# Will this change to a Trainium2 kernel pass its check?

The kernel runs 3 model parts in a row (siglip, confl, internlm) on the 8 cores of one Trainium2 chip. It is written with Tile and Bass and kept as a source tree under src/, which a build step joins into one file. The check builds it, runs it in the instruction-level simulator with the race detector on, and compares the outputs with a reference. The source before the change passes.

## The change

~~~diff
--- a/src/common/outputs.py
+++ b/src/common/outputs.py
@@ -16,9 +16,9 @@
     for rank, _ in arms(eng):
         if rank == 0:
             eng.wait_ge(sem, COUNT * sends)
-def send_blocks(nc, s, every, src, sem):
-    part = src.rearrange_multi_partition("(q i) w -> q i w", i=16)
-    nc.gpsimd.remote_dma_broadcast_einops(every, part, remote_sem=sem, local_sem=s.sent, repeat="R q i w -> S (R i) q w")
+def send_columns(nc, s, every, src, sem):
+    for rank, to in arms(nc.gpsimd):
+        nc.gpsimd.remote_dma(every[:, rank, :], src, remote_sem=sem, local_sem=s.sent0, pid=to.pnc, routing_id=to.rid, dma_engine_mask=ENGINES)
 def store(eng, out, full, here=True):
     view = lambda t: t.rearrange("(r p) c -> p r c", p=128)
     eng.dma_start(out=view(out), in_=view(full), cond=here)
--- a/src/common/plan.py
+++ b/src/common/plan.py
@@ -40,7 +40,7 @@
     yield chain(68288, 70336, ("inverse", BF, 128, 3, 128))
     yield chain(67776, 86272, ("it1", F, 128, 256), ("it2", F, 128, 128), ("rot", F, 128, 128), ("prod", F, 128, 256), ("vT", BF, 128, 128),
                 ("vN", BF, 128, 128), ("qI", BF, 128, 128, 2), ("sT", F, 128, 256), ("im", F, 128, 4), ("isum", F, 128, 8),
-                ("iP", F, 128, 2, 128), ("iPb", BF, 128, 2, 128), ("idiag", BF, 128, 2, 128), ("iPT", BF, 128, 128, 2), ("mixI", BF, 128, 256))
+                ("iP", F, 128, 2, 128), ("iPb", BF, 128, 2, 128), ("idiag", BF, 128, 2, 128), ("iPT", BF, 128, 128, 2), ("mixI", BF, 128, 2, 2, 64), ("y2o", BF, 128, 256))
 def weights():
     yield chain(86272, 94464, ("normS", BF, 128, 2, 288), ("normL", BF, 128, 10, 256))
     yield chain(94880, 128480, ("sw_qkv", BF, 128, 3, 9, 144), ("sw_o", BF, 128, 2, 1152), ("sw_up", BF, 128, 9, 538), ("sw_down", BF, 128, 5, 1152))
@@ -50,7 +50,7 @@
     yield chain(128480, 175584, ("cw_f1up", BF, 128, 8, 512), ("cw_f1down", BF, 128, 4, 1024), ("cw_qkv", BF, 128, 3, 8, 128), ("cw_o", BF, 128, 1, 1024),
                 ("cw_pw1", BF, 128, 2, 8, 128), ("cw_pw2", BF, 128, 1, 1024), ("cw_f2up", BF, 128, 8, 512), ("cw_f2down", BF, 128, 4, 1024))
     yield chain(128480, 144864, ("iw_qkv", BF, 128, 16, 512))
-    yield chain(144864, 153056, ("iw_o", BF, 128, 2, 2048))
+    yield chain(144864, 153056, ("iw_o", BF, 128, 16, 256))
     yield chain(175584, SLAB, ("kTc", BF, 128, 128, 128))
     yield chain(191968, 208352, ("rowT", BF, 1, 2048), ("sg_qkv", BF, 128, 3, 9, 144))
     yield chain(175584, 191968, ("rowC", BF, 1, 4096))
--- a/src/common/sems.py
+++ b/src/common/sems.py
@@ -3,7 +3,7 @@
 vec_in1 vec_in2 vec_in3 qk_pe qk_dve qk_act v_pe
 v_act v_dve res_pe h1_act h1_dve vec_in cst_dve vec_pe vec_dve rot_pe rot_dve
 rot_act tab_pe tab_dve norm_in row_in glu_pe glu_act glu_dve cv_pe cv_dve cv_tr
-cv_act sent sent0 norm_in2 kt_pe kt_act il_pe il_dve il_act il_sq fold_dve il_fold
+cv_act sent sent0 norm_in2 y2_pe y2_act kt_pe kt_act il_pe il_dve il_act il_sq fold_dve il_fold
 fold_pe fold_w fold_k hand_pe y_dve""".split()
 HALVES = ["own_pe", "own_dve", "own_act", "res_in"]
 REMOTE = ["gat0", "gat1", "sct00", "sct01", "sct10", "sct11", "conv", "yout0", "yout1", "yout2", "last", "free", "hello"]
--- a/src/common/split.py
+++ b/src/common/split.py
@@ -1,7 +1,7 @@
 ALL = ("core_a", "core_b", "hbm")
 COLS = """siglip_w_q siglip_w_k siglip_w_v siglip_w_up confl_w_f1up confl_w_q confl_w_k confl_w_v confl_taps
-confl_w_f2up internlm_w_q internlm_w_k internlm_w_v""".split()
-ROWS = """siglip_w_o siglip_w_down confl_w_f1down confl_w_o confl_w_pw2 confl_w_f2down internlm_w_o""".split()
+confl_w_f2up internlm_w_q internlm_w_k internlm_w_v internlm_w_o""".split()
+ROWS = """siglip_w_o siglip_w_down confl_w_f1down confl_w_o confl_w_pw2 confl_w_f2down""".split()
 VECS = """siglip_b_q siglip_b_k siglip_b_v siglip_b_up confl_b_f1up confl_b_q confl_b_k confl_b_v confl_g_dw
 confl_b_dw confl_b_f2up""".split()
 CACHE = ["internlm_k_past", "internlm_v_past"]
--- a/src/confl/plan.py
+++ b/src/confl/plan.py
@@ -19,13 +19,15 @@
 def load_first(nc, a, stream, ins):
     for i, n, k in ((F1UP, "f1up", 8), (F1DOWN, "f1down", 4)):
         stream.load(nc.sync, i, a[f"cw_{n}"][:, :, :], rows(ins[f"confl_w_{n}"], k))
-def load(nc, a, stream, ins):
+def load(nc, a, stream, ins, which):
     g = lambda n: ins[f"confl_{n}"]
     put = lambda i, out, in_: stream.load(nc.sync, i, out, in_)
-    for i, n in enumerate("qkv"):
-        put(WQ + i, a["cw_qkv"][:, i, :, :], rows(g(f"w_{n}"), 8))
-    put(WO, a["cw_o"][:, :, :], rows(g("w_o"), 1))
-    put(PW2, a["cw_pw2"][:, :, :], rows(g("w_pw2"), 1))
+    if which == WQ:
+        for i, n in enumerate("qkv"):
+            put(WQ + i, a["cw_qkv"][:, i, :, :], rows(g(f"w_{n}"), 8))
+    else:
+        name = {WO: "o", PW2: "pw2"}[which]
+        put(which, a[f"cw_{name}"][:, :, :], rows(g(f"w_{name}"), 1))
 def load_rows(nc, a, stream, ins):
     for n, (i, k) in ROW.items():
         stream.load(nc.scalar, i, a["brow"][:, k, 0:256], ins[f"confl_{n}"].rearrange("(g w) -> g w", g=4))
@@ -38,13 +40,13 @@
 def norm_rows(nc, s, ins, rows):
     for i, n in enumerate(NORM):
         for j in range(2):
-            nc.scalar.dma_start(out=rows[2 * i + j, :], in_=ins["confl_" + ("g_", "b_")[j] + n]).then_inc(s.row_in, 16)
+            nc.gpsimd.dma_start(out=rows[2 * i + j, :], in_=ins["confl_" + ("g_", "b_")[j] + n]).then_inc(s.row_in, 16)
 def norms(nc, a, s, rows):
     nc.sync.wait_ge(s.row_in, 160)
     for g in range(4):
         src = rows[:, 256 * g : 256 * g + 256].unsqueeze(0).broadcast_to([32, 10, 256])
         nc.sync.dma_start(out=a["normL"][32 * g : 32 * g + 32, :, :], in_=src).then_inc(s.norm_in2, 16)
-def load_last(nc, a, stream, ins, which):
+def load_last(eng, a, stream, ins, which):
     name, k = ("f2up", 8) if which == F2UP else ("f2down", 4)
-    stream.load(nc.sync, which, a[f"cw_{name}"][:, :, :], rows(ins[f"confl_w_{name}"], k))
+    stream.load(eng, which, a[f"cw_{name}"][:, :, :], rows(ins[f"confl_w_{name}"], k))
 
--- a/src/internlm/mix.py
+++ b/src/internlm/mix.py
@@ -1,51 +1,55 @@
 from src.common import exchange, outputs
 from src.common.exchange import ARRIVE
+from src.common.warm import warm
 from src.internlm import plan
 from src.internlm.config import B
+BANKS = (7, 4)
+OUT = 0
+def residual(nc, a, s):
+    nc.tensor.wait_ge(s.y_dve, 3)
+    nc.tensor.matmul(a.f32(6, 256), a["perm"][:, :], a["y1_1"][:, :], start=True, stop=True).then_inc(s.y2_pe, 1)
+    nc.scalar.wait_ge(s.y2_pe, 1)
+    nc.scalar.copy(a["y2"][:, :], a.f32(6, 256)).then_inc(s.y2_act, 1)
+def columns(a):
+    return a["recv1"][:, 0:1, 0:256]
+def scatter(nc, a, s):
+    nc.gpsimd.wait_ge(s.y2_act, 1)
+    exchange.scatter(nc, s, columns(a), a["y2"][:, :].unsqueeze(1), s.free)
 def values(nc, a, s, stream):
-    t, ps = nc.tensor, a.f32(7, 256)
-    out = ps.rearrange("p (g b) -> p b g", g=2)
+    t, n = nc.tensor, B // 2
     t.wait_ge(s.il_dve, 6)
     t.wait_ge(s.il_act, 3)
-    t.matmul(ps, a["vN"][:, :], a["idiag"][:, :, :].rearrange("p g b -> p (g b)"), start=True, stop=False, skip_group_check=True)
-    for b in range(B):
-        part, c = divmod(b, plan.VB)
-        if b % plan.KB == 0 and b // plan.KB in plan.VAL:
-            t.wait_ge(*stream.at(plan.VAL[b // plan.KB]))
-        x = t.matmul(out[:, b, :], a[f"v{part}"][:, c, :], a["iPT"][:, b, :], start=False, stop=b == B - 1, skip_group_check=True)
+    for half, bank in enumerate(BANKS):
+        ps, mine = a.f32(bank, 2 * n), slice(half * n, half * n + n)
+        out = ps.rearrange("p (g b) -> p b g", g=2)
+        t.matmul(ps.rearrange("p (g b) -> p g b", g=2), a["vN"][:, :], a["idiag"][:, :, mine], start=True, stop=False, skip_group_check=True)
+        for b in range(B)[mine]:
+            part, c = divmod(b, plan.VB)
+            if b % plan.KB == 0 and b // plan.KB in plan.VAL:
+                t.wait_ge(*stream.at(plan.VAL[b // plan.KB]))
+            x = t.matmul(out[:, b - half * n, :], a[f"v{part}"][:, c, :], a["iPT"][:, b, :], start=False, stop=b % n == n - 1, skip_group_check=True)
+        x.then_inc(s.il_pe, 1)
+        nc.vector.wait_ge(s.il_pe, 10 + half)
+        nc.vector.tensor_copy(a["mixI"][:, half, :, :], ps.rearrange("p (g b) -> p g b", g=2)).then_inc(s.il_dve, 1)
+def gather(nc, a, s):
+    nc.gpsimd.wait_ge(s.il_dve, 8)
+    exchange.gather(nc, s, a["hall0"][:, :, 0:256], a["mixI"][:, :, :, :].rearrange("p z g b -> p (z g b)"), s.gat[0])
+def project(nc, a, s, stream, arrived):
+    t, ps = nc.tensor, a.f32(OUT, 256)
+    t.wait_ge(*stream.at(plan.WO))
+    t.wait_ge(s.free, ARRIVE)
+    t.matmul(ps, a["ident"][:, :], columns(a)[:, 0, :], start=True, stop=False, skip_group_check=True)
+    warm(nc, a, 10, 1)
+    t.wait_ge(s.gat[0], ARRIVE * arrived)
+    for k in range(16):
+        r, g = divmod(k, 2)
+        for half in range(2):
+            lo = half * 128 + g * 64
+            rows = slice(half * 64, half * 64 + 64)
+            x = t.matmul(ps[rows, :], a["hall0"][:, r, lo : lo + 64], a["iw_o"][:, k, :], start=False, stop=k == 15, skip_group_check=True)
     x.then_inc(s.il_pe, 1)
-    nc.vector.wait_ge(s.il_pe, 10)
-    nc.vector.tensor_copy(a["mixI"][:, :], ps).then_inc(s.il_dve, 1)
-def project(nc, a, s, stream):
-    t, part = nc.tensor, flat(a["part1"])
-    t.wait_ge(*stream.at(plan.WO))
-    t.wait_ge(s.il_dve, 7)
-    for n, bank in enumerate((0, 1, 2, 3)):
-        cols = slice(n * 512, n * 512 + 512)
-        for g in range(2):
-            x = t.matmul(a.f32(bank), a["mixI"][:, g * 128 : g * 128 + 128], a["iw_o"][:, g, cols], start=g == 0, stop=g == 1)
-        x.then_inc(s.il_pe, 1)
-        eng, sem, count = ((nc.scalar, s.il_act, 5), (nc.vector, s.il_dve, 8))[n % 2]
-        eng.wait_ge(s.il_pe, 11 + n)
-        (eng.tensor_copy if n % 2 else eng.copy)(part[:, cols], a.f32(bank)).then_inc(sem, 1)
-        nc.gpsimd.wait_ge(sem, count + n // 2)
-        exchange.scatter(nc, s, flat(a["recv1"])[:, cols].unsqueeze(1), part[:, cols].unsqueeze(1), arrival(s, n)[0])
-def arrival(s, n):
-    sem, rounds = ((s.sct[1][0], 7), (s.sct[1][1], 7), (s.conv, 2), (s.free, 1))[n]
-    return sem, ARRIVE * rounds
-def flat(t):
-    return t.rearrange("p u f -> p (u f)")[:, 0:2048]
-def collect(nc, a, s):
-    t, ps, recv, y2 = nc.tensor, a.f32(6, 256), flat(a["recv1"]), a["y2"]
-    t.matmul(ps, a["perm"][:, :], a["y1_1"][:, :], start=True, stop=False, skip_group_check=True)
-    for g in range(4):
-        rows = slice(32 * g, 32 * g + 32)
-        t.wait_ge(*arrival(s, g))
-        for z in range(2):
-            x = t.matmul(ps[rows, :], a["sel"][:, z, :], recv[:, (2 * g + z) * 256 : (2 * g + z) * 256 + 256], start=False, stop=z == 1, skip_group_check=True)
-        x.then_inc(s.il_pe, 1)
-        nc.vector.wait_ge(s.il_pe, 15 + g)
-        nc.vector.tensor_copy(y2[rows, :], ps[rows, :]).then_inc(s.il_dve, 1)
-        nc.gpsimd.wait_ge(s.il_dve, 10 + g)
-        outputs.send_blocks(nc, s, a["y2all"][:, 2 * g : 2 * g + 2, :], y2[rows, :], s.last)
+    nc.vector.wait_ge(s.il_pe, 12)
+    nc.vector.tensor_copy(a["y2o"][:, :], ps).then_inc(s.il_dve, 1)
+    nc.gpsimd.wait_ge(s.il_dve, 9)
+    outputs.send_columns(nc, s, a["y2all"], a["y2o"][:, :], s.last)
 
--- a/src/internlm/plan.py
+++ b/src/internlm/plan.py
@@ -8,21 +8,21 @@
         vec.add(f"ilm_g{t}", ins["internlm_g_a"][1024 * t : 1024 * t + 1024], 8)
     for n in ("cos", "sin"):
         row.add(n, ins[f"internlm_{n}"][0, :], starts=(0, 64))
-def keys(nc, a, stream, ins, chunks):
+def keys(eng, a, stream, ins, chunks):
     src = ins["internlm_k_past"].rearrange("(c b) k (q r) e -> c (b k q) (r e)", b=KB, q=KQ)
     for c in chunks:
-        stream.load(nc.sync, KEY[c], a["kTc"][:, KB * c : KB * c + KB, :].rearrange("p b e -> p (b e)"), src[c, :, :])
-def values(nc, a, stream, ins, first, end):
+        stream.load(eng, KEY[c], a["kTc"][:, KB * c : KB * c + KB, :].rearrange("p b e -> p (b e)"), src[c, :, :])
+def values(eng, a, stream, ins, first, end):
     src = ins["internlm_v_past"].rearrange("b k s e -> s (b k) e")
     c, lo = divmod(KB * first, VB)
     n = KB * (end - first)
-    stream.load(nc.sync, VAL[first], a[f"v{c}"][:, lo : lo + n, :], src[:, KB * first : KB * end, :])
-def weights(nc, a, stream, ins, which):
+    stream.load(eng, VAL[first], a[f"v{c}"][:, lo : lo + n, :], src[:, KB * first : KB * end, :])
+def weights(eng, a, stream, ins, which):
     for i in which:
         w, lo = ins[f"internlm_w_{'qkv'[i]}"], (0, 256, 384)[i]
         for t in range(2):
             out = a["iw_qkv"][:, 8 * t : 8 * t + 8, lo : lo + w.shape[1]]
-            stream.load(nc.sync, W[2 * i + t], out, w[1024 * t : 1024 * t + 1024, :].rearrange("(p c) n -> p c n", c=8))
-def last(nc, a, stream, ins):
-    stream.load(nc.sync, WO, a["iw_o"][:, :, :], ins["internlm_w_o"].rearrange("(g p) n -> p g n", p=128))
+            stream.load(eng, W[2 * i + t], out, w[1024 * t : 1024 * t + 1024, :].rearrange("(p c) n -> p c n", c=8))
+def last(eng, a, stream, ins):
+    stream.load(eng, WO, a["iw_o"][:, :, :], ins["internlm_w_o"].rearrange("(k p) n -> p k n", p=128))
 
--- a/src/prologue.py
+++ b/src/prologue.py
@@ -19,56 +19,43 @@
     vectors.load(nc.sync, vt, a["rowT"], s.vec_in3)
     vectors.load(nc.sync, vc, a["rowC"], s.vec_in2, slice(-cplan.PIDS))
     vectors.load(nc.scalar, vc, a["rowC"], s.vec_in2, slice(-cplan.PIDS, None))
+    here = nc.sync.partition_id() < 1
     nc.tensor.wait_ge(s.con_dve, 1)
     ps = a.f32(7, vs.w)
     vectors.columns(nc, a, vs, a["rowS"], ps, (s.vec_in, 16 * splan.FIRST), s.vec_pe, slice(0, 18))
     nc.vector.wait_ge(s.vec_pe, 1)
     nc.vector.tensor_copy(a["biasA"][:, :], ps[:, 0:9])
     nc.vector.tensor_copy(a["gainA"][:, :], ps[:, 9:18]).then_inc(s.col_dve, 1)
-    return pid
-def small(nc, a, s, stream, ins):
+    return pid, here
+def small(nc, a, s, stream, ins, rows):
     for eng in (nc.scalar, nc.gpsimd):
         eng.wait_ge(s.gat[1], ARRIVE)
     splan.load_norm(nc, a, s, ins)
+    cplan.norm_rows(nc, s, ins, rows)
     splan.load_rows(nc, a, stream, ins)
     cplan.load_rows(nc, a, stream, ins)
-def weights(nc, a, s, stream, ins):
-    nc.sync.wait_ge(s.gat[1], ARRIVE)
+def bulk(nc, a, s, stream, ins, rows):
+    wait = lambda sem, n: nc.sync.wait_ge(sem, ARRIVE * n)
+    keys = lambda *r: iplan.keys(nc.sync, a, stream, ins, range(*r))
+    wait(s.gat[1], 1)
     splan.load_rest(nc, a, s, stream, ins)
     cplan.load_first(nc, a, stream, ins)
-def later(nc, a, s, stream, ins, rows):
-    wait = lambda sem, n: nc.sync.wait_ge(sem, ARRIVE * n)
-    keys = lambda *r: iplan.keys(nc, a, stream, ins, range(*r))
-    values = lambda *r: iplan.values(nc, a, stream, ins, *r)
-    weights = lambda *r: iplan.weights(nc, a, stream, ins, range(*r))
+    cplan.norms(nc, a, s, rows)
     nc.sync.wait_ge(s.vec_pe, 4)
     wait(s.gat[1], 2)
-    cplan.norms(nc, a, s, rows)
-    cplan.load(nc, a, stream, ins)
+    cplan.load(nc, a, stream, ins, cplan.WQ)
     wait(s.sct[0][1], 2)
     keys(0, 3)
+    cplan.load(nc, a, stream, ins, cplan.WO)
     wait(s.sct[1][1], 2)
     keys(3, 5)
+    cplan.load(nc, a, stream, ins, cplan.PW2)
     wait(s.sct[0][1], 3)
     keys(5, 6)
     wait(s.gat[1], 4)
-    cplan.load_last(nc, a, stream, ins, cplan.F2UP)
-    values(0, 2)
+    iplan.weights(nc.sync, a, stream, ins, range(3))
+    iplan.values(nc.sync, a, stream, ins, 0, 2)
     keys(6, 7)
-    wait(s.gat[1], 5)
-    weights(1, 3)
-    keys(7, 8)
-    wait(s.conv, 1)
-    weights(1)
-    wait(s.sct[1][1], 5)
-    cplan.load_last(nc, a, stream, ins, cplan.F2DOWN)
-    wait(s.sct[1][1], 6)
-    iplan.last(nc, a, stream, ins)
-    values(2, 3)
-    values(3, 4)
-    wait(s.gat[1], 7)
-    values(4, 6)
-    values(6, 8)
 def columns(nc, a, s, vs, vt, vc):
     ps = a.f32(7, vs.w)
     nc.tensor.wait_ge(s.col_dve, 1)
--- a/src/schedule.py
+++ b/src/schedule.py
@@ -10,6 +10,7 @@
 from src.confl import plan as cplan
 from src.confl import qkv as cqkv
 from src.internlm import keys, mix, scores, spread
+from src.internlm import plan as iplan
 from src.internlm import qkv as iqkv
 from src.siglip import attn as sattn
 from src.siglip import chain as schain
@@ -17,7 +18,8 @@
 from src.siglip import start
 ACT = mybir.ActivationFunctionType
 BF = mybir.dt.bfloat16
-def blocks(nc, a, s, stream, ins, pid, vs, vc, full, norms):
+def blocks(nc, a, s, stream, ins, pid, vs, vc, full):
+    act = nc.scalar
     S, C = (lambda n: a["vecS"][:, vs.col[n] :]), (lambda n: a["vecC"][:, vc.col[n] :])
     C1 = lambda n: C(n)[:, 0:1]
     key = lambda c: keys.chunk(nc, a, s, stream, c, (4, 7))
@@ -28,7 +30,6 @@
     keep = lambda h, k: own.save(nc, a, s, h, k, 256)
     sattn.run(nc, a, s, stream)
     table(nc, a, ACT.Gelu_apprx_tanh, 0)
-    cplan.norm_rows(nc, s, ins, norms)
     warm(nc, a, 5, 4)
     schain.settle(nc, a, s, 0)
     own.launch(nc, a, s, 0, 0, 288)
@@ -39,7 +40,6 @@
     warm(nc, a, 7, 4)
     up_bias = a["vecS"][:, vs.col["b_up"] : vs.col["b_up"] + 4], S("b_up_t")
     sff.up(nc, a, s, stream, 0, up_bias, {})
-    cplan.load_gated(nc, a, s, ins, pid)
     tables.loaded(nc, s, stream)
     tables.expand(nc, a, s, stream, a["taps"])
     cqkv.clear(nc, a, s)
@@ -72,6 +72,7 @@
     cqkv.project(nc, a, s, stream, 1, 4, C1)
     table(nc, a, ACT.Exp, 2)
     cqkv.rotate(nc, a, s, 1)
+    cplan.load_gated(nc, a, s, ins, pid)
     keep(1, 2)
     outputs.send(nc, s, s.yout0, *((full[0], a[f"y0_{h}"][:, :], h) for h in range(2)))
     attn.run(nc, a, s, stream, 8, 4, (32, 28, 4), 3)
@@ -89,6 +90,9 @@
     warm(nc, a, 5, 2)
     conv.glu(nc, a, s, stream, 0, 5, C1)
     warm(nc, a, 4, 2)
+    act.wait_ge(s.gat[1], ARRIVE * 5)
+    cplan.load_last(act, a, stream, ins, cplan.F2UP)
+    iplan.keys(act, a, stream, ins, (7,))
     conv.glu(nc, a, s, stream, 1, 5, C1)
     table(nc, a, ACT.Silu, 4)
     nc.tensor.wait_ge(s.kt_act, 6)
@@ -99,10 +103,14 @@
     for h in range(2):
         own.seed(nc, a, s, h, 4, 256)
     nc.tensor.wait_ge(s.kt_act, 10)
+    act.wait_ge(s.conv, ARRIVE)
+    cplan.load_last(act, a, stream, ins, cplan.F2DOWN)
     conv.norm(nc, a, s, C1)
     for j, h in enumerate((1, 0)):
         conv.project(nc, a, s, stream, h, (40 + 4 * j, 32 + 2 * j, 8 + 2 * j), {})
     nc.tensor.wait_ge(s.cv_dve, 4)
+    act.wait_ge(s.sct[1][1], ARRIVE * 5)
+    iplan.last(act, a, stream, ins)
     for h in (1, 0):
         got(h, 4, 1.0, True)
         go(h, 4, 3)
@@ -118,7 +126,10 @@
     up2(0, 1, {})
     down2(0, 1, {})
     own.seed(nc, a, s, 1, 5, 256)
-    up2(1, 0, {3: lambda: got(1, 5, 0.5, True)})
+    up2(1, 0, {2: lambda: got(1, 5, 0.5, True)})
+    act.wait_ge(s.sct[1][1], ARRIVE * 6)
+    for c in (2, 3):
+        iplan.values(act, a, stream, ins, c, c + 1)
     def last_norm():
         own.average(nc, a, s, 1, 5)
         chain.final(nc, a, s, 1, 5)
@@ -129,9 +140,14 @@
     rest = []
     down2(1, 0, {0: last_norm, 2: last_spread}, rest)
     spread.launch(nc, a, s)
-    nc.gpsimd.wait_ge(s.gat[1], 112)
+    mix.residual(nc, a, s)
+    nc.gpsimd.wait_ge(s.gat[1], ARRIVE * 7)
     for send in rest:
         send()
+    mix.scatter(nc, a, s)
+    act.wait_ge(s.gat[1], ARRIVE * 7)
+    for c in (4, 6):
+        iplan.values(act, a, stream, ins, c, c + 2)
     key(7)
     warm(nc, a, 20, 0)
 def tail(nc, a, s, full):
@@ -142,11 +158,8 @@
     scores.cached(nc, a, s, lambda: (own.seed(nc, a, s, 0, 5, 256), own.total(nc, a, s, 0, 5, 256)))
     scores.softmax(nc, a, s, lambda: own.add(nc, a, s, 0, 5, 256, 0.5))
     own.rows(nc, a, s, 0, own.place(a, 0, 5, 256))
-    outputs.arrived(nc.sync, s.yout0, 2)
-    nc.sync.wait_ge(s.il_pe, 8)
-    nc.sync.nop().then_inc(s.fin, 1)
-    outputs.arrived(nc.sync, s.yout1, 1)
-    nc.sync.nop().then_inc(s.fin1, 1)
+    outputs.arrived(nc.scalar, s.yout1, 1)
+    nc.scalar.nop().then_inc(s.fin1, 1)
     own.average(nc, a, s, 0, 5)
     chain.final(nc, a, s, 0, 5)
 def run(tc, ins, outs):
@@ -162,27 +175,27 @@
     norms = nc.dram_tensor("norms", [10, 1024], BF)
     done = {(s.fin, 1): [full[0][:, :]], (s.fin1, 1): [full[2][:, :]], (s.fin3, 1): [full[1][:, :]], (s.fin2, 1): a.listed(None, range(8)) + [norms[:, :]]}
     with tc.tile_critical(name="layers", done=done):
-        pid = prologue.first(nc, a, s, stream, ins, vs, vc, vt)
+        pid, here = prologue.first(nc, a, s, stream, ins, vs, vc, vt)
         start.run(nc, a, s, stream, a["vecS"][:, vs.col["b_q"] :], lambda: prologue.columns(nc, a, s, vs, vt, vc),
-                  lambda: prologue.small(nc, a, s, stream, ins))
-        prologue.weights(nc, a, s, stream, ins)
-        prologue.later(nc, a, s, stream, ins, norms[:, :])
-        blocks(nc, a, s, stream, ins, pid, vs, vc, full, norms[:, :])
+                  lambda: prologue.small(nc, a, s, stream, ins, norms[:, :]))
+        prologue.bulk(nc, a, s, stream, ins, norms[:, :])
+        blocks(nc, a, s, stream, ins, pid, vs, vc, full)
         tail(nc, a, s, full)
-        mix.values(nc, a, s, stream)
-        mix.project(nc, a, s, stream)
         nc.gpsimd.wait_ge(s.y_dve, 4)
         outputs.send(nc, s, s.yout2, (full[1], a["y1_0"][:, :], 0))
-        mix.collect(nc, a, s)
-        outputs.arrived(nc.sync, s.yout2, 1)
-        nc.sync.nop().then_inc(s.fin3, 1)
-        nc.gpsimd.wait_ge(s.sent, 16 * (1 + 24 + 14 + 4 + 4))
-        nc.gpsimd.wait_ge(s.sent0, outputs.ENGINES.bit_count() * 4)
+        mix.values(nc, a, s, stream)
+        outputs.arrived(nc.scalar, s.yout2, 1)
+        nc.scalar.nop().then_inc(s.fin3, 1)
+        mix.gather(nc, a, s)
+        mix.project(nc, a, s, stream, 7)
+        outputs.arrived(nc.sync, s.yout0, 2)
+        nc.sync.nop().then_inc(s.fin, 1)
+        nc.gpsimd.wait_ge(s.sent, 16 * (1 + 24 + 15 + 1))
+        nc.gpsimd.wait_ge(s.sent0, outputs.ENGINES.bit_count() * 5)
         nc.gpsimd.wait_ge(s.hello, 16)
-        nc.gpsimd.wait_ge(s.last, 16 * 4)
+        outputs.arrived(nc.gpsimd, s.last, 1)
         nc.gpsimd.nop().then_inc(s.fin2, 1)
-    here = nc.sync.partition_id() < 1
     for i in (0, 2, 1):
         outputs.store(nc.sync, rows[i], full[i], here)
-    nc.sync.dma_start(out=outs[2][:, :], in_=a["y2all"][:, :, :].rearrange("p q w -> p (q w)"))
+    nc.sync.dma_start(out=outs[2][:, :], in_=a["y2all"][:, :, :].rearrange("p q w -> p (q w)"), cond=here)
 
~~~

## Review

Nothing has been printed yet except the change itself, which moves the InternLM output projection from a row split with four scatters to a column split with a gather. In which order do blocks, tail and run in src/schedule.py issue their phases, and what stands ahead of the moved loads on the scalar and gpsimd engines?

~~~text
$ cat -n src/schedule.py | sed -n '18,97p'
18	ACT = mybir.ActivationFunctionType
19	BF = mybir.dt.bfloat16
20	def blocks(nc, a, s, stream, ins, pid, vs, vc, full, norms):
21	    S, C = (lambda n: a["vecS"][:, vs.col[n] :]), (lambda n: a["vecC"][:, vc.col[n] :])
22	    C1 = lambda n: C(n)[:, 0:1]
23	    key = lambda c: keys.chunk(nc, a, s, stream, c, (4, 7))
24	    got = lambda h, k, factor, seeded=False: chain.collect(nc, a, s, h, k, factor, seeded)
25	    take = lambda h: chain.handover(nc, a, s, h, 1, 288)
26	    go = lambda h, k, n: chain.settle(nc, a, s, h, k, n)
27	    out = lambda h, k: own.launch(nc, a, s, h, k, 256)
28	    keep = lambda h, k: own.save(nc, a, s, h, k, 256)
29	    sattn.run(nc, a, s, stream)
30	    table(nc, a, ACT.Gelu_apprx_tanh, 0)
31	    cplan.norm_rows(nc, s, ins, norms)
32	    warm(nc, a, 5, 4)
33	    schain.settle(nc, a, s, 0)
34	    own.launch(nc, a, s, 0, 0, 288)
35	    schain.collect(nc, a, s, 1)
36	    warm(nc, a, 4, 4)
37	    schain.settle(nc, a, s, 1)
38	    own.launch(nc, a, s, 1, 0, 288)
39	    warm(nc, a, 7, 4)
40	    up_bias = a["vecS"][:, vs.col["b_up"] : vs.col["b_up"] + 4], S("b_up_t")
41	    sff.up(nc, a, s, stream, 0, up_bias, {})
42	    cplan.load_gated(nc, a, s, ins, pid)
43	    tables.loaded(nc, s, stream)
44	    tables.expand(nc, a, s, stream, a["taps"])
45	    cqkv.clear(nc, a, s)
46	    sff.down(nc, a, s, stream, 0, {})
47	    sff.up(nc, a, s, stream, 1, up_bias, {3: lambda: take(0), 4: lambda: go(0, 1, 0)})
48	    sff.down(nc, a, s, stream, 1, {1: lambda: out(0, 1)})
49	    table(nc, a, ACT.Silu, 1)
50	    tables.turn(nc, a, s)
51	    warm(nc, a, 3, 4)
52	    up1 = lambda h, hooks: ff.up(nc, a, s, stream, h, "f1", 10 + 4 * h, 3, C("b_f1up"), cplan.F1UP, hooks)
53	    down1 = lambda h, hooks: ff.down(nc, a, s, stream, h, "f1", 10 + 4 * h, (24 + 4 * h, 20 + 4 * h, 4), cplan.F1DOWN, hooks)
54	    up1(0, {2: lambda: take(1), 3: lambda: go(1, 1, 0)})
55	    down1(0, {0: lambda: out(1, 1)})
56	    nc.tensor.wait_ge(s.tab_dve, 3)
57	    key(0)
58	    nc.tensor.wait_ge(s.up_act, 14)
59	    up1(1, {2: lambda: got(0, 2, 0.5), 3: lambda: go(0, 2, 1)})
60	    down1(1, {})
61	    nc.gpsimd.wait_ge(s.sct[1][1], ARRIVE * 3)
62	    out(0, 2)
63	    own.seed(nc, a, s, 1, 2, 256)
64	    key(1)
65	    got(1, 2, 0.5, True)
66	    go(1, 2, 1)
67	    nc.tensor.wait_ge(s.kt_act, 4)
68	    cqkv.project(nc, a, s, stream, 0, 4, C1)
69	    out(1, 2)
70	    cqkv.rotate(nc, a, s, 0)
71	    warm(nc, a, 12, 5)
72	    cqkv.project(nc, a, s, stream, 1, 4, C1)
73	    table(nc, a, ACT.Exp, 2)
74	    cqkv.rotate(nc, a, s, 1)
75	    keep(1, 2)
76	    outputs.send(nc, s, s.yout0, *((full[0], a[f"y0_{h}"][:, :], h) for h in range(2)))
77	    attn.run(nc, a, s, stream, 8, 4, (32, 28, 4), 3)
78	    table(nc, a, ACT.Sigmoid, 3)
79	    go(0, 3, 2)
80	    out(0, 3)
81	    key(2)
82	    keep(0, 3)
83	    got(1, 3, 1.0, True)
84	    go(1, 3, 2)
85	    out(1, 3)
86	    keep(1, 3)
87	    for b in range(4):
88	        mlp.free(nc, s, b)
89	    warm(nc, a, 5, 2)
90	    conv.glu(nc, a, s, stream, 0, 5, C1)
91	    warm(nc, a, 4, 2)
92	    conv.glu(nc, a, s, stream, 1, 5, C1)
93	    table(nc, a, ACT.Silu, 4)
94	    nc.tensor.wait_ge(s.kt_act, 6)
95	    conv.taps(nc, a, s)
96	    iqkv.angles(nc, a)
97	    for c in (3, 4):
~~~

The part of blocks up to line 97 is printed; the remaining lines hold the rest of blocks, tail and run. Which phases and waits follow line 97 in src/schedule.py?

~~~text
$ cat -n src/schedule.py | sed -n '98,175p'
98	        keys.chunk(nc, a, s, stream, c, (2, 3))
99	    for h in range(2):
100	        own.seed(nc, a, s, h, 4, 256)
101	    nc.tensor.wait_ge(s.kt_act, 10)
102	    conv.norm(nc, a, s, C1)
103	    for j, h in enumerate((1, 0)):
104	        conv.project(nc, a, s, stream, h, (40 + 4 * j, 32 + 2 * j, 8 + 2 * j), {})
105	    nc.tensor.wait_ge(s.cv_dve, 4)
106	    for h in (1, 0):
107	        got(h, 4, 1.0, True)
108	        go(h, 4, 3)
109	        out(h, 4)
110	        for c in (5, 6) if h else ():
111	            key(c)
112	        keep(h, 4)
113	    warm(nc, a, 5, 2)
114	    up2 = lambda j, h, hooks: ff.up(nc, a, s, stream, h, "f2", 18 + 4 * j, 6, C("b_f2up"), cplan.F2UP, hooks)
115	    down2 = lambda j, h, hooks, later=None: ff.down(nc, a, s, stream, h, "f2", 18 + 4 * j, (48 + 4 * j, 36 + 4 * j, 12), cplan.F2DOWN, hooks, later)
116	    for t in range(2):
117	        iqkv.fold(nc, a, s, stream, C(f"ilm_g{t}"), t)
118	    up2(0, 1, {})
119	    down2(0, 1, {})
120	    own.seed(nc, a, s, 1, 5, 256)
121	    up2(1, 0, {3: lambda: got(1, 5, 0.5, True)})
122	    def last_norm():
123	        own.average(nc, a, s, 1, 5)
124	        chain.final(nc, a, s, 1, 5)
125	        spread.square(nc, a, s)
126	    def last_spread():
127	        spread.average(nc, a, s, 13)
128	        spread.normalize(nc, a, s)
129	    rest = []
130	    down2(1, 0, {0: last_norm, 2: last_spread}, rest)
131	    spread.launch(nc, a, s)
132	    nc.gpsimd.wait_ge(s.gat[1], 112)
133	    for send in rest:
134	        send()
135	    key(7)
136	    warm(nc, a, 20, 0)
137	def tail(nc, a, s, full):
138	    outputs.send(nc, s, s.yout1, (full[2], a["y1_1"][:, :], 0))
139	    table(nc, a, ACT.Exp, 5)
140	    iqkv.project(nc, a, s, 7)
141	    iqkv.rotate(nc, a, s)
142	    scores.cached(nc, a, s, lambda: (own.seed(nc, a, s, 0, 5, 256), own.total(nc, a, s, 0, 5, 256)))
143	    scores.softmax(nc, a, s, lambda: own.add(nc, a, s, 0, 5, 256, 0.5))
144	    own.rows(nc, a, s, 0, own.place(a, 0, 5, 256))
145	    outputs.arrived(nc.sync, s.yout0, 2)
146	    nc.sync.wait_ge(s.il_pe, 8)
147	    nc.sync.nop().then_inc(s.fin, 1)
148	    outputs.arrived(nc.sync, s.yout1, 1)
149	    nc.sync.nop().then_inc(s.fin1, 1)
150	    own.average(nc, a, s, 0, 5)
151	    chain.final(nc, a, s, 0, 5)
152	def run(tc, ins, outs):
153	    nc = tc.nc
154	    ins = {n: t[(slice(None),) * len(t.shape)] for n, t in ins.items()}
155	    a = Arena(nc, plan.SLAB)
156	    for table in plan.tables():
157	        a.place(table)
158	    s, stream = Sems(tc), Stream(tc)
159	    vs, vc, vt = vectors.Vectors(), vectors.Vectors(), vectors.Vectors()
160	    rows = (outs[0], outs[1][0:256, :], outs[1][256:512, :])
161	    full = [nc.dram_tensor(f"full{i}", list(o.shape), BF) for i, o in enumerate(rows)]
162	    norms = nc.dram_tensor("norms", [10, 1024], BF)
163	    done = {(s.fin, 1): [full[0][:, :]], (s.fin1, 1): [full[2][:, :]], (s.fin3, 1): [full[1][:, :]], (s.fin2, 1): a.listed(None, range(8)) + [norms[:, :]]}
164	    with tc.tile_critical(name="layers", done=done):
165	        pid = prologue.first(nc, a, s, stream, ins, vs, vc, vt)
166	        start.run(nc, a, s, stream, a["vecS"][:, vs.col["b_q"] :], lambda: prologue.columns(nc, a, s, vs, vt, vc),
167	                  lambda: prologue.small(nc, a, s, stream, ins))
168	        prologue.weights(nc, a, s, stream, ins)
169	        prologue.later(nc, a, s, stream, ins, norms[:, :])
170	        blocks(nc, a, s, stream, ins, pid, vs, vc, full, norms[:, :])
171	        tail(nc, a, s, full)
172	        mix.values(nc, a, s, stream)
173	        mix.project(nc, a, s, stream)
174	        nc.gpsimd.wait_ge(s.y_dve, 4)
175	        outputs.send(nc, s, s.yout2, (full[1], a["y1_0"][:, :], 0))
~~~

Points to check are the sharing of banks 4, 6 and 0, the counts of gat[0], overwrites of recv1, and new waits on scalar. In the change, scalar waits stand between the two conv.glu calls and, one of them on s.conv, between conv.taps and conv.norm. In src/confl/conv.py, which engine issues the conv exchange and which work of scalar must precede it?

~~~text
$ cat -n src/confl/conv.py | sed -n '1,65p'
1	from concourse import mybir
2	from src.common import exchange, mlp, tokens
3	from src.common.exchange import ARRIVE
4	from src.common.rsqrt import rsqrt
5	from src.confl import plan
6	from src.confl.config import D, EPS, K, TAPS
7	ALU = mybir.AluOpType
8	ACT = mybir.ActivationFunctionType
9	AX = mybir.AxisListType
10	GLU = ((0, 1), (2, 3))
11	CV = (4, 7, 0, 1)
12	def glu(nc, a, s, stream, h, arrived, vec):
13	    t, hall, w = nc.tensor, a[f"hall{h}"], a["cw_pw1"]
14	    t.wait_ge(s.gat[h], ARRIVE * arrived)
15	    t.wait_ge(s.pw_in, 32)
16	    for i in (1, 0):
17	        for c in range(K):
18	            x = t.matmul(a.f32(GLU[h][i], 256), w[:, i, c, :], tokens.half(hall, c), start=c == 0, stop=c == K - 1)
19	        x.then_inc(s.glu_pe, 1)
20	    nc.scalar.wait_ge(s.glu_pe, 2 * h + 1)
21	    nc.scalar.activation(a["sig"][:, h, :], a.f32(GLU[h][1], 256), ACT.Sigmoid, bias=vec("b_gate")).then_inc(s.glu_act, 1)
22	    nc.vector.wait_ge(s.glu_act, h + 1)
23	    nc.vector.wait_ge(s.glu_pe, 2 * h + 2)
24	    nc.vector.scalar_tensor_tensor(a["uT"][:, 7 + 256 * h : 263 + 256 * h], a.f32(GLU[h][0], 256), vec("b_u"), a["sig"][:, h, :], ALU.add, ALU.mult).then_inc(s.glu_dve, 1)
25	def taps(nc, a, s):
26	    p, v = nc.tensor, nc.vector
27	    for t in range(4):
28	        p.wait_ge(s.glu_dve, 2 if t else 1)
29	        for j in range(TAPS):
30	            x = p.matmul(a.f32(CV[t], 128), a["uT"][:, t * 128 + j : t * 128 + j + 128], a["diag"][:, j, :], start=j == 0, stop=j == TAPS - 1)
31	        x.then_inc(s.cv_pe, 1)
32	        v.wait_ge(s.cv_pe, t + 1)
33	        v.bn_stats(a["cst"][:, t, :], a.f32(CV[t], 128))
34	        v.drain()
35	        v.bn_aggr(a["cmv"][:, t, :], a["cst"][:, t, :])
36	    mv, sq = a["cmv"], a["csq"][:, 0, :]
37	    v.drain()
38	    v.tensor_tensor(sq, mv[:, :, 0], mv[:, :, 0], ALU.mult)
39	    v.drain()
40	    v.tensor_tensor(mv[:, :, 1], mv[:, :, 1], sq, ALU.add).then_inc(s.cst_dve, 1)
41	    nc.gpsimd.wait_ge(s.cst_dve, 1)
42	    exchange.gather(nc, s, a["cstall"][:, :, :], mv[:, :, :].rearrange("p t z -> p (t z)"), s.conv)
43	def norm(nc, a, s, vec):
44	    v, tot, sq = nc.vector, a["ctot"], a["csq"][:, 0, :]
45	    v.wait_ge(s.conv, ARRIVE)
46	    v.tensor_reduce(tot[:, :, :], a["cstall"][:, :, :].rearrange("p r (t z) -> p z t r", z=2), AX.X, ALU.add)
47	    v.drain()
48	    v.tensor_scalar(tot[:, :, :], tot[:, :, :], 0.125, None, ALU.mult)
49	    v.drain()
50	    v.tensor_tensor(sq, tot[:, 0, :], tot[:, 0, :], ALU.mult)
51	    v.drain()
52	    v.scalar_tensor_tensor(tot[:, 1, :], sq, EPS, tot[:, 1, :], ALU.subtract, ALU.subtract)
53	    rs = rsqrt(v, tot[:, 1, :], a["csq"])
54	    v.drain()
55	    for n, t in enumerate((2, 3, 0, 1)):
56	        h = t // 2
57	        v.tensor_scalar(a["cn"][:, t, :], a.f32(CV[t], 128), tot[:, 0, t : t + 1], rs[:, t : t + 1], ALU.subtract, ALU.mult).then_inc(s.cv_dve, 1)
58	        nc.tensor.wait_ge(s.cv_dve, n + 1)
59	        nc.tensor.transpose(a.b16(2 + h, 256)[:, (t % 2) * 128 : (t % 2) * 128 + 128], a["cn"][:, t, :], a["ident"][:, :]).then_inc(s.cv_tr, 1)
60	        if t % 2:
61	            nc.scalar.wait_ge(s.cv_tr, n + 1)
62	            nc.scalar.activation(a["mixT"][:, 0, h * 256 : h * 256 + 256], a.b16(2 + h, 256), ACT.Silu, bias=vec("b_dw"), scale=vec("g_dw")).then_inc(s.cv_act, 1)
63	def project(nc, a, s, stream, h, pieces, hooks):
64	    lhs = lambda m, u: a["mixT"][:, 0, h * 256 + u * 128 : h * 256 + u * 128 + 128]
65	    mlp.down(mlp.steps(nc, a, s, h, pieces, D, lhs, [128], a["cw_pw2"], [(s.cv_act, 2 - h)], stream.at(plan.PW2), (1, 3), banks=CV), hooks)
~~~

conv.taps issues the conv gather at line 42, ahead of conv.norm at line 43, after the scalar glu work. In src/common/own.py, which banks do seed, total, average and rows use, and what does launch wait for?

~~~text
$ cat -n src/common/own.py | sed -n '1,76p'
1	from concourse import mybir
2	from src.common import exchange
3	from src.common.exchange import ARRIVE
4	from src.common.rsqrt import rsqrt1
5	ALU = mybir.AluOpType
6	BANK = 5
7	BIAS = (0, 1, 4, 5, 6, 7)
8	DIRECT = ((3, 4), (2, 3, 4, 5))
9	HALVED = (2, 5)
10	def place(a, h, k, W):
11	    return a.f32(BANK + h, W) if k in DIRECT[h] else a["xown"][:, h, 0:W]
12	def ones(a, h, k):
13	    return (a["selh"], a["selgh"]) if k in DIRECT[h] and k in HALVED else (a["sel"], a["selg"])
14	def stat(a, h):
15	    return a.bank[BANK + h][:, 500:502]
16	def epsilon(nc, a, h, k, first):
17	    return nc.tensor.matmul(stat(a, h), a["ones1"][:, :], a["eps"][:, int(k > 0), :], start=first, stop=False, skip_group_check=True)
18	def seed(nc, a, s, h, k, W):
19	    t, ps, direct = nc.tensor, a.f32(BANK + h, W), k in DIRECT[h]
20	    t.wait_ge(s.own_dve[h], 2 * k + 2)
21	    t.wait_ge(s.own_act[h], sum(j < k for j in DIRECT[h]))
22	    if direct:
23	        t.matmul(ps, a["ident32"][:, :], a["xown"][:, h, 0:W], start=True, stop=False, skip_group_check=True)
24	    epsilon(nc, a, h, k, not direct)
25	    t.matmul(ps, ones(a, h, k)[1][:, :], a["brow"][:, BIAS[k], 0:W], start=False, stop=False, skip_group_check=True)
26	def total(nc, a, s, h, k, W):
27	    t, ps, recv, sel = nc.tensor, a.f32(BANK + h, W), a[f"recv{h}"], ones(a, h, k)[0]
28	    for u in range(2):
29	        t.wait_ge(s.sct[h][u], ARRIVE * (k + 1))
30	        for g in range(4):
31	            i = t.matmul(ps[32 * g : 32 * g + 32, :], sel[:, u, :], recv[:, u, g * W : g * W + W], start=False, stop=u == 1, skip_group_check=True)
32	    i.then_inc(s.own_pe[h], 1)
33	def add(nc, a, s, h, k, W, factor):
34	    v, x = nc.vector, a["xown"][:, h, 0:W]
35	    v.drain()
36	    v.wait_ge(s.own_pe[h], 2 * k + 2)
37	    if k not in DIRECT[h]:
38	        v.scalar_tensor_tensor(x, a.f32(BANK + h, W), factor, x, ALU.mult, ALU.add)
39	        v.drain()
40	def update(nc, a, s, h, k, W, factor=1.0):
41	    add(nc, a, s, h, k, W, factor)
42	    rows(nc, a, s, h, place(a, h, k, W))
43	def rows(nc, a, s, h, x):
44	    v, st, mv = nc.vector, a["st"][:, h, :], a["mv"][:, h, :]
45	    v.bn_stats(st, x)
46	    v.drain()
47	    v.bn_aggr(mv, st)
48	    v.drain()
49	    v.scalar_tensor_tensor(mv[:, 1:2], mv[:, 0:1], mv[:, 0:1], mv[:, 1:2], ALU.mult, ALU.add).then_inc(s.own_dve[h], 1)
50	def average(nc, a, s, h, k):
51	    nc.tensor.wait_ge(s.own_dve[h], 2 * k + 3)
52	    nc.tensor.matmul(stat(a, h), a["gsum"][:, :], a["mv"][:, h, :], start=False, stop=True, skip_group_check=True).then_inc(s.own_pe[h], 1)
53	def moments(nc, a, s, h, k):
54	    v, ps, tot = nc.vector, stat(a, h), a["tot"][:, h, :]
55	    v.wait_ge(s.own_pe[h], 2 * k + 3)
56	    v.tensor_scalar(tot[:, 2:3], ps[:, 0:1], ps[:, 0:1], ps[:, 1:2], ALU.mult, ALU.subtract)
57	    return ps[:, 0:1], rsqrt1(v, tot[:, 2:3], a["nw"][:, h, :])
58	def normalize(nc, a, s, h, k, W, gain, bias):
59	    v, xn, tmp = nc.vector, a[f"xn{h}"][:, 0:W], a[f"tmp{h}"][:, 0:W]
60	    mean, r = moments(nc, a, s, h, k)
61	    v.scalar_tensor_tensor(tmp, place(a, h, k, W), mean, gain, ALU.subtract, ALU.mult)
62	    v.drain()
63	    v.scalar_tensor_tensor(xn, tmp, r, bias, ALU.mult, ALU.add)
64	    turn(nc, a, s, h, W)
65	def turn(nc, a, s, h, W):
66	    v, xn, K = nc.vector, a[f"xn{h}"][:, 0:W], W // 32
67	    v.drain()
68	    v.transpose(a[f"hsend{h}"][:, 0:W].rearrange("p (c t) -> p c t", c=K), xn.rearrange("p (q c) -> p c q", c=K)).then_inc(s.own_dve[h], 1)
69	def save(nc, a, s, h, k, W):
70	    nc.scalar.wait_ge(s.own_dve[h], 2 * k + 4)
71	    nc.scalar.copy(a["xown"][:, h, 0:W], place(a, h, k, W)).then_inc(s.own_act[h], 1)
72	def launch(nc, a, s, h, k, W, hold=True):
73	    nc.gpsimd.wait_ge(s.own_dve[h], 2 * k + 4)
74	    exchange.gather(nc, s, a[f"hall{h}"][:, :, 0:W], a[f"hsend{h}"][:, 0:W], s.gat[h])
75	    if hold:
76	        nc.gpsimd.wait_ge(s.gat[h], ARRIVE * (k + 2))
~~~

The lines show bank 5 plus half: half 1 accumulates in bank 6, and for k=5 place returns that bank because 5 is in DIRECT[1]. The new residual overwrites bank 6 after y_dve 3. Does src/internlm/spread.py read bank 6 for its square or normalize, and in what order?

~~~text
$ cat -n src/internlm/spread.py | sed -n '1,26p'
1	from concourse import mybir
2	from src.common import exchange
3	from src.common.rsqrt import rsqrt1
4	from src.internlm.config import EPS
5	ALU = mybir.AluOpType
6	BANK = 6
7	def square(nc, a, s):
8	    v, y, tmp = nc.vector, a["y1_1"][:, :], a["tmp1"][:, 0:256]
9	    v.drain()
10	    v.tensor_tensor_reduce(tmp, y, y, 1.0, 0.0, ALU.mult, ALU.add, a["mv"][:, 1, 0:1]).then_inc(s.il_sq, 1)
11	def average(nc, a, s, own_done):
12	    nc.tensor.wait_ge(s.il_sq, 1)
13	    nc.tensor.wait_ge(s.own_dve[1], own_done)
14	    nc.tensor.matmul(a.f32(BANK, 1), a["gsum"][:, :], a["mv"][:, 1, 0:1], start=True, stop=True).then_inc(s.il_pe, 1)
15	def normalize(nc, a, s):
16	    v, tot, xn = nc.vector, a["tot"][:, 1, :], a["xn1"][:, 0:256]
17	    v.wait_ge(s.il_pe, 1)
18	    v.tensor_scalar(tot[:, 1:2], a.f32(BANK, 1), -1.0 / 256, -EPS, ALU.mult, ALU.add)
19	    r = rsqrt1(v, tot[:, 1:2], a["nw"][:, 1, :])
20	    v.drain()
21	    v.tensor_scalar(xn, a["y1_1"][:, :], r, None, ALU.mult)
22	    v.drain()
23	    v.transpose(a["hsend1"][:, 0:256].rearrange("p (c t) -> p c t", c=8), xn.rearrange("p (q c) -> p c q", c=8)).then_inc(s.il_dve, 1)
24	def launch(nc, a, s):
25	    nc.gpsimd.wait_ge(s.il_dve, 1)
26	    exchange.gather(nc, s, a["hall1"][:, :, 0:256], a["hsend1"][:, 0:256], s.gat[1])
~~~

Spread line 14 writes bank 6 column 0, and vector reads it at line 18 after il_pe 1; the y_dve counter is raised elsewhere. Which instruction in src/confl/chain.py raises y_dve, and to which count for half 1 at k=5?

~~~text
$ cat -n src/confl/chain.py | sed -n '1,33p'
1	from src.common import own
2	from src.confl.config import W
3	MOVES = ((0, 0, 256, 0, 0), (1, 0, 32, 0, 256), (1, 32, 224, 1, 0), (2, 0, 64, 1, 224), (2, 64, 192, 2, 0), (3, 0, 96, 2, 192), (3, 96, 160, 3, 0))
4	def collect(nc, a, s, h, k, factor, seeded=False):
5	    seeded or own.seed(nc, a, s, h, k, W)
6	    own.total(nc, a, s, h, k, W)
7	    own.update(nc, a, s, h, k, W, factor)
8	def handover(nc, a, s, h, k, Ws):
9	    v, t, x, y, ps = nc.vector, nc.tensor, a["xown"][:, h, :], a[f"y0_{h}"], a.f32(own.BANK + h, Ws)
10	    own.seed(nc, a, s, h, k, Ws)
11	    own.total(nc, a, s, h, k, Ws)
12	    v.drain()
13	    v.wait_ge(s.own_pe[h], 2 * k + 2)
14	    v.tensor_tensor(y[:, :], ps, x[:, 0:Ws], own.ALU.add).then_inc(s.y_dve, 1)
15	    t.wait_ge(s.y_dve, h + 1)
16	    for g, lo, n, src, first in MOVES:
17	        t.matmul(ps[32 * g : 32 * g + 32, lo : lo + n], a["ident"][:, 32 * src : 32 * src + 32], y[:, first : first + n], start=True, stop=True, skip_group_check=True)
18	    own.epsilon(nc, a, h, k, False).then_inc(s.hand_pe, 1)
19	    v.wait_ge(s.hand_pe, h + 1)
20	    v.tensor_copy(x[:, 0:W], ps[:, 0:W])
21	    v.drain()
22	    own.rows(nc, a, s, h, x[:, 0:W])
23	def norm(a, n):
24	    return a["normL"][:, 2 * n, :], a["normL"][:, 2 * n + 1, :]
25	def settle(nc, a, s, h, k, n):
26	    own.average(nc, a, s, h, k)
27	    own.normalize(nc, a, s, h, k, W, *norm(a, n))
28	def final(nc, a, s, h, k):
29	    v, x, tmp, (gain, bias) = nc.vector, own.place(a, h, k, W), a[f"tmp{h}"][:, 0:W], norm(a, 4)
30	    mean, r = own.moments(nc, a, s, h, k)
31	    v.scalar_tensor_tensor(tmp, x, mean, gain, own.ALU.subtract, own.ALU.mult)
32	    v.drain()
33	    v.scalar_tensor_tensor(a[f"y1_{h}"][:, :], tmp, r, bias, own.ALU.mult, own.ALU.add).then_inc(s.y_dve, 1)
~~~

y_dve 3 comes from the earlier chain.final. down2 and up2 end up in src/common/mlp.py; the change to src/schedule.py moves the hook of up2(1, 0) from 3 to 2. How do up, down and free order their banks, counts and hooks there?

~~~text
$ cat -n src/common/mlp.py | sed -n '1,57p'
1	from concourse import mybir
2	from src.common import exchange, tokens
3	from src.common.exchange import ARRIVE
4	ACT = mybir.ActivationFunctionType
5	def up(nc, a, s, h, n, K, w, sizes, func, bias, arrived, loaded, hooks):
6	    t, hall, hid = nc.tensor, a[f"hall{h}"], a[f"hid{h}"]
7	    t.wait_ge(s.gat[h], ARRIVE * arrived)
8	    t.wait_ge(*loaded)
9	    for m, rows in enumerate(sizes):
10	        ps = a.f32((n + m) % 2, 256)
11	        free(nc, s, (n + m) % 2)
12	        if n + m > 1:
13	            t.wait_ge(s.up_act, n + m - 1)
14	        for c in range(K):
15	            i = t.matmul(ps[0:rows, :], w(c, m), tokens.half(hall, c), start=c == 0, stop=c == K - 1)
16	        i.then_inc(s.up_pe, 1)
17	        nc.scalar.wait_ge(s.up_pe, n + m + 1)
18	        nc.scalar.activation(hid[0:rows, m, :], ps[0:rows, :], func, bias=bias(m)[0:rows, 0:1]).then_inc(s.up_act, 1)
19	        hooks.get(m, lambda: None)()
20	def pieces(D):
21	    return [(u, lo, min(512, D - lo)) for u in range(2) for lo in range(0, D, 512)]
22	def free(nc, s, bank):
23	    if bank in s.pieces:
24	        nc.tensor.wait_ge(*s.pieces.pop(bank))
25	def steps(nc, a, s, h, n, D, lhs, sizes, w, ready, loaded, dve=(), later=None, banks=(2, 3)):
26	    t, part, count = nc.tensor, a[f"part{h}"], len(pieces(D)) // 2
27	    def copied(q):
28	        mine = sum(p in dve for p in range(q))
29	        return n[1] + q - mine, n[2] + mine
30	    def step(q, u, lo, cols):
31	        if q == 0:
32	            t.wait_ge(*loaded)
33	        bank = banks[(n[0] + q) % len(banks)]
34	        free(nc, s, bank)
35	        ps, on_dve = a.f32(bank, cols), q in dve
36	        s.pieces[bank] = (s.dn_dve, copied(q + 1)[1]) if on_dve else (s.dn_act, copied(q + 1)[0])
37	        for m, rows in enumerate(sizes):
38	            if q == 0 or (u == 1 and lo == 0):
39	                t.wait_ge(*ready[m] if q == 0 else ready[-1])
40	            i = t.matmul(ps, lhs(m, u), w[0:rows, m, lo : lo + cols], start=m == 0, stop=m == len(sizes) - 1)
41	        i.then_inc(s.dn_pe, 1)
42	        eng = nc.vector if on_dve else nc.scalar
43	        eng.wait_ge(s.dn_pe, n[0] + q + 1)
44	        out = part[:, u, lo : lo + cols]
45	        (eng.tensor_copy(out, ps) if on_dve else eng.copy(out, ps)).then_inc(s.dn_dve if on_dve else s.dn_act, 1)
46	        if q % count == count - 1:
47	            send = lambda: scatter(nc, a, s, h, u, D, copied(q + 1))
48	            send() if later is None else later.append(send)
49	    return [lambda q=q, p=p: step(q, *p) for q, p in enumerate(pieces(D))]
50	def down(todo, hooks):
51	    for q, step in enumerate(todo):
52	        step()
53	        hooks.get(q, lambda: None)()
54	def scatter(nc, a, s, h, u, D, copies):
55	    nc.gpsimd.wait_ge(s.dn_act, copies[0])
56	    nc.gpsimd.wait_ge(s.dn_dve, copies[1])
57	    exchange.scatter(nc, s, a[f"recv{h}"][:, u : u + 1, 0:D], a[f"part{h}"][:, u : u + 1, 0:D], s.sct[h][u])
~~~

The hooks of up run after each m, those of down after each piece. The scores phase runs between the residual and mix.values, which now uses banks 7 and 4. Which banks, il_pe, il_dve and il_act counts does src/internlm/scores.py use, and what does it leave pending when mix.values starts?

~~~text
$ cat -n src/internlm/scores.py | sed -n '1,63p'
1	from concourse import mybir
2	from src.internlm.config import B, SCALE
3	ALU = mybir.AluOpType
4	ACT = mybir.ActivationFunctionType
5	AX = mybir.AxisListType
6	LATE = 96
7	def cached(nc, a, s, hook):
8	    t, ps = nc.tensor, a.f32(2, 256)
9	    out = ps.rearrange("p (g b) -> p b g", g=2)
10	    t.wait_ge(s.il_dve, 2)
11	    for b in range(B):
12	        if b == LATE:
13	            t.wait_ge(s.il_dve, 3)
14	            for g in range(2):
15	                x = t.matmul(fresh(a)[:, g : g + 1], a["prod"][:, g * B : g * B + B], a["ones"][:, 0:1], start=True, stop=True, skip_group_check=True)
16	            x.then_inc(s.il_pe, 1)
17	        x = t.matmul(out[:, b, :], a["kTc"][:, b, :], a["qI"][:, b, :], start=b == 0, stop=b == B - 1, skip_group_check=True)
18	    x.then_inc(s.il_pe, 1)
19	    nc.scalar.wait_ge(s.il_pe, 6)
20	    nc.scalar.copy(a["sT"][:, :], ps).then_inc(s.il_act, 1)
21	    t.wait_ge(s.il_act, 1)
22	    t.transpose(a.b16(6, B), a["vT"][:, :], a["ident"][:, :]).then_inc(s.il_pe, 1)
23	    nc.scalar.wait_ge(s.il_pe, 7)
24	    nc.scalar.copy(a["vN"][:, :], a.b16(6, B)).then_inc(s.il_act, 1)
25	    t.wait_ge(s.il_act, 2)
26	    for g in range(2):
27	        x = t.transpose(a.f32(3, 256)[:, g * 128 : g * 128 + 128], a["sT"][:, g * 128 : g * 128 + 128], a["ident32"][:, :])
28	    x.then_inc(s.il_pe, 1)
29	    hook()
30	def fresh(a):
31	    return a.bank[1][:, 256:258]
32	def softmax(nc, a, s, gap):
33	    v, sc = a.f32(3, 256).rearrange("p (g s) -> p g s", g=2), nc.scalar
34	    d, m, sn, t = nc.vector, a["im"], fresh(a), a["isum"]
35	    d.wait_ge(s.il_pe, 8)
36	    d.tensor_reduce(m[:, 0:2], v, AX.X, ALU.max)
37	    d.drain()
38	    d.tensor_tensor(m[:, 0:2], m[:, 0:2], sn, ALU.max)
39	    d.drain()
40	    d.tensor_scalar(m[:, 2:4], m[:, 0:2], -SCALE, None, ALU.mult).then_inc(s.il_dve, 1)
41	    sc.wait_ge(s.il_dve, 4)
42	    for g in range(2):
43	        sc.activation(a["iP"][:, g, :], v[:, g, :], ACT.Exp, bias=m[:, 2 + g : 3 + g], scale=SCALE, accum_out=t[:, g : g + 1])
44	        x = sc.activation(t[:, 2 + g : 3 + g], sn[:, g : g + 1], ACT.Exp, bias=m[:, 2 + g : 3 + g], scale=SCALE)
45	    x.then_inc(s.il_act, 1)
46	    gap()
47	    d.wait_ge(s.il_act, 4)
48	    d.tensor_tensor(t[:, 4:6], t[:, 0:2], t[:, 2:4], ALU.add)
49	    d.drain()
50	    d.reciprocal(t[:, 6:8], t[:, 4:6])
51	    d.drain()
52	    for g in range(2):
53	        x = d.tensor_scalar(a["iPb"][:, g, :], a["iP"][:, g, :], t[:, 6 + g : 7 + g], None, ALU.mult)
54	    x.then_inc(s.il_dve, 1)
55	    for g in range(2):
56	        d.tensor_scalar(a["idiag"][:, g, :], a["ident"][:, :], t[:, 2 + g : 3 + g], t[:, 6 + g : 7 + g], ALU.mult, ALU.mult)
57	    nc.tensor.wait_ge(s.il_dve, 5)
58	    pt = a.b16(4, 256)
59	    for g in range(2):
60	        x = nc.tensor.transpose(pt[:, g * 128 : g * 128 + 128], a["iPb"][:, g, :], a["ident"][:, :])
61	    x.then_inc(s.il_pe, 1)
62	    d.wait_ge(s.il_pe, 9)
63	    d.tensor_copy(a["iPT"][:, :, :], pt.rearrange("p (g b) -> p b g", g=2)).then_inc(s.il_dve, 1)
~~~

For bank 6, the down pieces still matter. In src/confl/ff.py, which pieces of down2(1, 0) does vector copy, and could a wait of piece 3 order the residual after spread.py line 18?

~~~text
$ cat -n src/confl/ff.py | sed -n '1,11p'
1	from concourse import mybir
2	from src.common import mlp
3	from src.confl.config import D, FF, K
4	ACT = mybir.ActivationFunctionType
5	def up(nc, a, s, stream, h, f, n, arrived, bias, load, hooks):
6	    cols = a[f"cw_{f}up"][:, :, :].rearrange("p c (q m) -> p c m q", m=len(FF))
7	    mlp.up(nc, a, s, h, n, K, lambda c, m: cols[:, c, m, :], FF, ACT.Silu, lambda m: bias[:, m : m + 1], arrived, stream.at(load), hooks)
8	def down(nc, a, s, stream, h, f, n, pieces, load, hooks, later=None):
9	    lhs = lambda m, u: a[f"hid{h}"][:, m, u * 128 : u * 128 + 128]
10	    ready = [(s.up_act, n + m + 1) for m in range(len(FF))]
11	    mlp.down(mlp.steps(nc, a, s, h, pieces, D, lhs, FF, a[f"cw_{f}down"], ready, stream.at(load), (), later), hooks)
~~~

The f2 pieces are copied by scalar since dve is empty, and piece 3 waits on dn_act for bank 3; so that wait does not order the residual after line 18. The scalar copies and PE waits elsewhere also decide whether bank 0, 4 and 7 are free for mix. Which banks and counts do project and rotate in src/internlm/qkv.py use?

~~~text
$ cat -n src/internlm/qkv.py | sed -n '1,51p'
1	from concourse import mybir
2	from src.common import tokens
3	from src.common.exchange import ARRIVE
4	from src.internlm import plan
5	from src.internlm.config import B, K
6	ALU = mybir.AluOpType
7	OUT = ((0, 0), (0, B), (1, 0), (7, 0))
8	HALF = (slice(0, 64), slice(64, 128))
9	def fold(nc, a, s, stream, gains, t):
10	    v = nc.vector
11	    for i in range(3):
12	        v.wait_ge(*stream.at(plan.W[2 * i + t]))
13	    t and v.drain()
14	    for c in range(K):
15	        w, g = a["iw_qkv"][:, c, :], gains[:, c : c + 1]
16	        if t:
17	            x = v.scalar_tensor_tensor(w, a["iw_qkv"][:, K + c, :], g, w, ALU.mult, ALU.add)
18	        else:
19	            x = v.tensor_scalar(w, w, g, None, ALU.mult)
20	    x.then_inc(s.il_fold, 1)
21	def project(nc, a, s, arrived):
22	    t = nc.tensor
23	    t.wait_ge(s.il_fold, 2)
24	    t.wait_ge(s.kt_act, 16)
25	    t.wait_ge(s.gat[1], ARRIVE * arrived)
26	    for m, (bank, lo) in enumerate(OUT):
27	        for c in range(K):
28	            w = a["iw_qkv"][:, c, m * B : m * B + B]
29	            x = t.matmul(a.bank[bank][:, lo : lo + B], w, tokens.tile(a["hall1"], c, 1), start=c == 0, stop=c == K - 1)
30	        m and x.then_inc(s.il_pe, 1)
31	    nc.scalar.wait_ge(s.il_pe, 4)
32	    nc.scalar.copy(a["vT"][:, :], a.f32(7, B)).then_inc(s.il_act, 1)
33	def angles(nc, a):
34	    nc.vector.tensor_scalar(a["taps"][HALF[1], 16:17], a["taps"][HALF[1], 16:17], -1.0, None, ALU.mult)
35	def turn(nc, a, ps, tmp, out):
36	    v, cos, sin = nc.vector, a["taps"][:, 15:16], a["taps"][:, 16:17]
37	    for z in range(2):
38	        v.tensor_scalar(tmp[HALF[z], :], ps[HALF[1 - z], :], sin[HALF[1 - z], :], None, ALU.mult)
39	    v.drain()
40	    return v.scalar_tensor_tensor(out, ps, cos, tmp, ALU.mult, ALU.add)
41	def rotate(nc, a, s):
42	    v = nc.vector
43	    q = a["qI"][:, :, :].rearrange("p b g -> p g b")
44	    by_group = lambda t: t.rearrange("p (g b) -> p g b", g=2)
45	    v.wait_ge(s.il_pe, 2)
46	    turn(nc, a, by_group(a.f32(0, 2 * B)), by_group(a["it1"][:, :]), q).then_inc(s.il_dve, 1)
47	    v.wait_ge(s.il_pe, 3)
48	    turn(nc, a, a.f32(1, B), a["it2"][:, 0:B], a["rot"][:, :])
49	    v.drain()
50	    k = a["rot"][:, :].unsqueeze(1).broadcast_to([128, 2, B])
51	    v.tensor_tensor(by_group(a["prod"][:, :]), q, k, ALU.mult).then_inc(s.il_dve, 1)
~~~

Tensor's waits on y_dve, il_dve and il_sq bear on the order of the residual. Which lines in src/ increment or wait for y_dve, il_dve or il_sq?

~~~text
$ grep -rnE '(s\.(y_dve|il_dve|il_sq|il_pe)\b|t, own\b)' src
src/schedule.py:146:    nc.sync.wait_ge(s.il_pe, 8)
src/schedule.py:174:        nc.gpsimd.wait_ge(s.y_dve, 4)
src/internlm/mix.py:8:    t.wait_ge(s.il_dve, 6)
src/internlm/mix.py:16:    x.then_inc(s.il_pe, 1)
src/internlm/mix.py:17:    nc.vector.wait_ge(s.il_pe, 10)
src/internlm/mix.py:18:    nc.vector.tensor_copy(a["mixI"][:, :], ps).then_inc(s.il_dve, 1)
src/internlm/mix.py:22:    t.wait_ge(s.il_dve, 7)
src/internlm/mix.py:27:        x.then_inc(s.il_pe, 1)
src/internlm/mix.py:28:        eng, sem, count = ((nc.scalar, s.il_act, 5), (nc.vector, s.il_dve, 8))[n % 2]
src/internlm/mix.py:29:        eng.wait_ge(s.il_pe, 11 + n)
src/internlm/mix.py:46:        x.then_inc(s.il_pe, 1)
src/internlm/mix.py:47:        nc.vector.wait_ge(s.il_pe, 15 + g)
src/internlm/mix.py:48:        nc.vector.tensor_copy(y2[rows, :], ps[rows, :]).then_inc(s.il_dve, 1)
src/internlm/mix.py:49:        nc.gpsimd.wait_ge(s.il_dve, 10 + g)
src/internlm/spread.py:10:    v.tensor_tensor_reduce(tmp, y, y, 1.0, 0.0, ALU.mult, ALU.add, a["mv"][:, 1, 0:1]).then_inc(s.il_sq, 1)
src/internlm/spread.py:12:    nc.tensor.wait_ge(s.il_sq, 1)
src/internlm/spread.py:14:    nc.tensor.matmul(a.f32(BANK, 1), a["gsum"][:, :], a["mv"][:, 1, 0:1], start=True, stop=True).then_inc(s.il_pe, 1)
src/internlm/spread.py:17:    v.wait_ge(s.il_pe, 1)
src/internlm/spread.py:23:    v.transpose(a["hsend1"][:, 0:256].rearrange("p (c t) -> p c t", c=8), xn.rearrange("p (q c) -> p c q", c=8)).then_inc(s.il_dve, 1)
src/internlm/spread.py:25:    nc.gpsimd.wait_ge(s.il_dve, 1)
src/internlm/scores.py:10:    t.wait_ge(s.il_dve, 2)
src/internlm/scores.py:13:            t.wait_ge(s.il_dve, 3)
src/internlm/scores.py:16:            x.then_inc(s.il_pe, 1)
src/internlm/scores.py:18:    x.then_inc(s.il_pe, 1)
src/internlm/scores.py:19:    nc.scalar.wait_ge(s.il_pe, 6)
src/internlm/scores.py:22:    t.transpose(a.b16(6, B), a["vT"][:, :], a["ident"][:, :]).then_inc(s.il_pe, 1)
src/internlm/scores.py:23:    nc.scalar.wait_ge(s.il_pe, 7)
src/internlm/scores.py:28:    x.then_inc(s.il_pe, 1)
src/internlm/scores.py:35:    d.wait_ge(s.il_pe, 8)
src/internlm/scores.py:40:    d.tensor_scalar(m[:, 2:4], m[:, 0:2], -SCALE, None, ALU.mult).then_inc(s.il_dve, 1)
src/internlm/scores.py:41:    sc.wait_ge(s.il_dve, 4)
src/internlm/scores.py:54:    x.then_inc(s.il_dve, 1)
src/internlm/scores.py:57:    nc.tensor.wait_ge(s.il_dve, 5)
src/internlm/scores.py:61:    x.then_inc(s.il_pe, 1)
src/internlm/scores.py:62:    d.wait_ge(s.il_pe, 9)
src/internlm/scores.py:63:    d.tensor_copy(a["iPT"][:, :, :], pt.rearrange("p (g b) -> p b g", g=2)).then_inc(s.il_dve, 1)
src/internlm/qkv.py:30:        m and x.then_inc(s.il_pe, 1)
src/internlm/qkv.py:31:    nc.scalar.wait_ge(s.il_pe, 4)
src/internlm/qkv.py:45:    v.wait_ge(s.il_pe, 2)
src/internlm/qkv.py:46:    turn(nc, a, by_group(a.f32(0, 2 * B)), by_group(a["it1"][:, :]), q).then_inc(s.il_dve, 1)
(46 lines in all)
~~~

Forty of the 46 matched lines were printed. The list of waits bears on bank 6; one more unread file is the entry of the gathers. Which gat rounds does src/siglip/start.py issue, so that round 7 of gat[0] is the new one?

~~~text
$ cat -n src/siglip/start.py | sed -n '1,26p'
1	from src.common import own
2	from src.siglip import entry, qkv
3	from src.siglip.config import W
4	def run(nc, a, s, stream, cols, finish, small):
5	    for h in range(2):
6	        entry.statistics(nc, a, s, h)
7	    for h in range(2):
8	        own.average(nc, a, s, h, -1)
9	    for h in range(2):
10	        entry.settle(nc, a, s, h)
11	        own.launch(nc, a, s, h, -1, W, h == 0)
12	    qkv.clear(nc, a, s)
13	    qkv.scale_k(nc, a, s, stream)
14	    for part in range(3):
15	        qkv.fold(nc, a, s, stream, part)
16	    qkv.scale(nc, a, s, stream, 0)
17	    finish()
18	    qkv.scale(nc, a, s, stream, 2)
19	    entry.residual(nc, a)
20	    qkv.biases(nc, a, s, cols)
21	    for h in range(2):
22	        qkv.keys(nc, a, s, h)
23	        qkv.order(nc, a, s, h)
24	        h or small()
25	    qkv.keep(nc, a, s)
26	    qkv.values(nc, a, s)
~~~

The lines showed start.run launching round -1 for both halves, so the half-0 rounds -1 to 4 make six and the new gather seventh. Does anything order the residual of bank 6 after the vector read at spread.py line 18?

## Verdict

1. The change sends the residual early, gathers mixI, splits internlm_w_o by columns and moves loads to scalar.
2. Bank 6 (fires): spread.py line 14 writes its column 0, and vector reads it at line 18 after il_pe 1. The old perm matmul stood in mix.collect, after tensor had waited for il_dve 7. The new mix.residual overwrites bank 6, columns 0 to 255, after y_dve 3. That increment comes from chain.final line 33, before line 18 in vector order. Between line 14 and the residual, tensor runs down2 piece 3, whose free waits for the scalar copy of piece 1 (ff.py line 11 has dve empty). il_dve 1 is awaited by gpsimd, not by tensor here. Nothing orders read and overwrite.
3. recv1: scatter follows gat[1] round 7, which follows each core's total of half 1; closed.
4. gat[0]: half-0 rounds -1 to 4 make six, the gather is the seventh; closed.
5. Banks 7, 4, 0: tensor waits il_dve 6 and il_act 3 after qkv.py and scores.py readers; closed.
6. Scalar waits: conv.taps line 42 issues its gather before the s.conv wait, and scatters precede the sct waits; no cycle seen.

Forecast: data race.

## The check

~~~text
tile_stack_siglip_confl_internlm.py: 41 modules, 1544 lines
E   concourse.bass_interp.WorkerRaceCondition: Worker process crashed during simulation: 1 (exit code 1), 2 (exit code 1), 3 (exit code 1), 4 (exit code 1), 5 (exit code 1), 6 (exit code 1), 7 (exit code 1), 8 (exit code 1)
E   Worker 1 raised bass_rust.PsumBankConflict: PSUM bank conflict (core 0): PE WRITE(bank6) and the earlier DVE READ(bank6) both use PSUM bank 6, partitions 0-31, and nothing orders them: the earlier instruction is DVE instruction #361 and engine PE is only synchronized with DVE instructions through #360. Two engines may not access one 2048-byte PSUM bank within the same 32-partition quadrant at the same time, reads included and whether or not their bytes overlap (here partitions 0-127 on DVE and 0-127 on PE): the bank is one single-ported RAM per partition and the hardware does not arbitrate. On trn2 the NEFF runs to completion and NRT reports TRAINIUM_NC_ERROR_TYPE_PSUM_COLLISION (NRT_EXEC_COMPLETED_WITH_ERR, code 1004), a colliding read can return corrupted data and a colliding Activation or DVE write is mostly dropped; measured for every pairing of a PE write, an Activation read or write and a DVE read or write in one block, clean across quadrants and across banks. Order the two with a semaphore wait, or put them on different banks. (neuron-cc's scheduler fences such pairs, in a
E   Prior Instruction I-3440 : DVE TensorScalarPtr wait:S[il_pe]>=1 out=[dt.float32@timed_kernel/tot_121_set+5:[[8, 128], [1, 1]]] in=[dt.float32@bank6_set:[[512, 128], [1, 1]], -0.00390625, -0.000001] op0=AluOpType.mult reverse0=False op1=AluOpType.add reverse1=False apply_transpose=False is_tensor_scalar_addr=False is_scalar_tensor_tensor=False is_tensor_tensor_scan=False negate_second_output=False  layer=timed_kernel
E   Current Instruction I-3463 :  PE Matmult wait:S[y_dve]>=3 out=[dt.float32@bank6_set:[[512, 128], [1, 256]]] in=[dt.bfloat16@timed_kernel/y1_1_126_set:[[256, 128], [1, 256]], dt.bfloat16@timed_kernel/perm_98_set:[[128, 128], [1, 128]]] start_tensor_calc=True stop_tensor_calc=True tile_size=(128, 128) tile_position=(0, 0)  update:S[y2_pe]++1 layer=timed_kernel
E   Prior READ AP: PhysicalAccessPattern(ap=[[512, 128], [1, 1]], offset=0, dtype=dt.float32, dynamic_ap_info=None, memref='bank6', memsetref='bank6_set', shape_register=None, bass_ap=None)
E   Current WRITE AP: PhysicalAccessPattern(ap=[[512, 128], [1, 256]], offset=0, dtype=dt.float32, dynamic_ap_info=None, memref='bank6', memsetref='bank6_set', shape_register=None, bass_ap=None)
E   Prior Instruction Traceback:
E     File "test_sim_stack_siglip_confl_internlm.py", line 1161, in test_tile_stack_siglip_confl_internlm
E       _rtest()
E     File "test_sim_stack_siglip_confl_internlm.py", line 867, in test_tile_stack_siglip_confl_internlm
E       _ret = tile_stack_siglip_confl_internlm_kernel(tc, ins, outs)
E     File "src/main.py:6, in tile_stack_siglip_confl_internlm_kernel
E       schedule__run(tc, ins, outs)
E     File "src/schedule.py:182, in schedule__run
E       schedule__blocks(nc, a, s, stream, ins, pid, vs, vc, full)
E     File "src/schedule.py:141, in schedule__blocks
E       down2(1, 0, {0: last_norm, 2: last_spread}, rest)
E     File "src/schedule.py:123, in <lambda>
E       down2 = lambda j, h, hooks, later=None: confl_ff__down(nc, a, s, stream, h, "f2", 18 + 4 * j, (48 + 4 * j, 36 + 4 * j, 12), confl_plan__F2DOWN, hooks, later)
E     File "src/confl/ff.py:11, in confl_ff__down
E       common_mlp__down(common_mlp__steps(nc, a, s, h, pieces, confl_config__D, lhs, confl_config__FF, a[f"cw_{f}down"], ready, stream.at(load), (), later), hooks)
E     File "src/common/mlp.py:53, in common_mlp__down
E       hooks.get(q, lambda: None)()
E     File "src/schedule.py:139, in last_spread
E       internlm_spread__normalize(nc, a, s)
E     File "src/internlm/spread.py:18, in internlm_spread__normalize
E       v.tensor_scalar(tot[:, 1:2], a.f32(internlm_spread__BANK, 1), -1.0 / 256, -internlm_config__EPS, internlm_spread__ALU.mult, internlm_spread__ALU.add)
E   Current Instruction Traceback:
E     File "test_sim_stack_siglip_confl_internlm.py", line 1161, in test_tile_stack_siglip_confl_internlm
E       _rtest()
E     File "test_sim_stack_siglip_confl_internlm.py", line 867, in test_tile_stack_siglip_confl_internlm
E       _ret = tile_stack_siglip_confl_internlm_kernel(tc, ins, outs)
E     File "src/main.py:6, in tile_stack_siglip_confl_internlm_kernel
E       schedule__run(tc, ins, outs)
E     File "src/schedule.py:182, in schedule__run
E       schedule__blocks(nc, a, s, stream, ins, pid, vs, vc, full)
E     File "src/schedule.py:143, in schedule__blocks
E       internlm_mix__residual(nc, a, s)
E     File "src/internlm/mix.py:10, in internlm_mix__residual
E       nc.tensor.matmul(a.f32(6, 256), a["perm"][:, :], a["y1_1"][:, :], start=True, stop=True).then_inc(s.y2_pe, 1)
E   (The other workers' errors are in this exception's `raised`, and on stderr.)
1 failed
~~~

## Finding the cause

The run answered that the detector does report it: a PSUM conflict on bank 6 between vector at spread.py line 18 and tensor at mix.py line 10. The residual should wait for il_dve 1, raised at spread.py line 23 after that read. Does the kernel pass with this wait?

The message names a PSUM bank conflict on bank 6 of core 0: tensor writes it at mix.py line 10 in residual, and nothing orders that after the vector read at spread.py line 18. Tensor runs spread.average at line 14 and raises il_pe; vector then reads column 0 of the bank. Tensor goes on with piece 3 of down2, whose free waits for a scalar copy, and reaches residual. Its wait for y_dve 3 is met by chain.final line 33, which vector executed before line 18. The call of mix.residual after spread.launch set this off; the old matmul in mix.collect came after waits for il_dve. Vector raises il_dve to 1 at spread.py line 23, after line 18 and after y1_1 is written, so a tensor wait for that count orders both.

~~~diff
--- a/src/internlm/mix.py
+++ b/src/internlm/mix.py
@@ -6,7 +6,7 @@
 BANKS = (7, 4)
 OUT = 0
 def residual(nc, a, s):
-    nc.tensor.wait_ge(s.y_dve, 3)
+    nc.tensor.wait_ge(s.il_dve, 1)
     nc.tensor.matmul(a.f32(6, 256), a["perm"][:, :], a["y1_1"][:, :], start=True, stop=True).then_inc(s.y2_pe, 1)
     nc.scalar.wait_ge(s.y2_pe, 1)
     nc.scalar.copy(a["y2"][:, :], a.f32(6, 256)).then_inc(s.y2_act, 1)
~~~

The conflict on bank 6 should be gone, since tensor then knows the vector transpose at spread.py line 23 and the earlier reads. The early scatter remains. The kernel likely passes; an open point is whether later new accesses, such as remote_dma into y2all, meet another report.

~~~text
tile_stack_siglip_confl_internlm.py: 41 modules, 1544 lines
Relative error of output 0 in the simulator: 3.650e-03
Relative error of output 1 in the simulator: 4.978e-03
Relative error of output 2 in the simulator: 6.418e-03
1 passed
~~~

## Why

In src/internlm/spread.py, tensor writes column 0 of PSUM bank 6 at line 14 and vector reads it at line 18. The new mix.residual has tensor overwrite columns 0 to 255 of that bank after waiting for s.y_dve at 3, which chain.final raises before line 18 in vector's order. In the first run worker 1 raised PsumBankConflict on this pair: the read was DVE #361, and PE was synchronized only through #360. With that wait alone replaced by s.il_dve at 1, raised at spread.py line 23, the check passed. Tensor's overwrite of bank 6 failed where no awaited vector count was raised after the line 18 read, and held after a wait for such an s.il_dve count: 3 before scores.py line 22 in the old source, 1 in the passing residual.

Read before the verdict: src/schedule.py:18-97, src/schedule.py:98-175, src/confl/conv.py:1-65, src/common/own.py:1-76, src/internlm/spread.py:1-26, src/confl/chain.py:1-33, src/common/mlp.py:1-57, src/internlm/scores.py:1-63, src/confl/ff.py:1-11, src/internlm/qkv.py:1-51, src/siglip/start.py:1-26.
